# Will this change to a Trainium2 kernel pass its check?

The kernel runs 3 model parts in a row (switch, bloom560, glmedge) on the 8 cores of one Trainium2 chip. It is written with Tile and Bass and kept as a source tree under src/, which a build step joins into one file. The check builds it, runs it in the instruction-level simulator with the race detector on, and compares the outputs with a reference. The source before the change passes.

## The change

~~~diff
--- a/src/bloom560/attention.py
+++ b/src/bloom560/attention.py
@@ -7,7 +7,7 @@
     def __init__(self, k, projections):
         super().__init__(k)
         a, self.projections = k.a, projections
-        self.key, self.v = a.k2, a.v2
+        self.key, self.values = a.k2, a.v2
         self.s, self.p, self.pt, self.nat, self.negm, self.rec, self.back = a.s2, a.p2, a.pt2, a.nat2, a.negm2, a.rec2, a.ident
     def wait_for(self, c, *what):
         for m in what:
--- a/src/common/columns.py
+++ b/src/common/columns.py
@@ -10,13 +10,13 @@
     return bunch(k, [(k.a.six, k.a.six[i : i + 1, 0 : vec[name].shape[0]], vec[name].unsqueeze(0)) for i, name in enumerate(SIXES)])
 def load_rest(k):
     a, st, ins = k.a, k.stream, k.ins
-    got = [st.load(a.eight, a.eight[i : i + 1, :], ins[name][:].unsqueeze(0)) for i, name in enumerate(EIGHTS[:2])]
-    got.append(st.load(a.eight, a.eight[2:4, :], ins["glmedge_g_m"][:].rearrange("(h f) -> h f", h=2)))
-    got.append(st.load(a.sloperow, a.sloperow[0:1, :], ins["bloom560_slope"][:].unsqueeze(0)))
+    for i, name in enumerate(EIGHTS[:2]):
+        st.load(a.eight, a.eight[i : i + 1, :], ins[name][:].unsqueeze(0))
+    st.load(a.eight, a.eight[2:4, :], ins["glmedge_g_m"][:].rearrange("(h f) -> h f", h=2))
+    st.load(a.sloperow, a.sloperow[0:1, :], ins["bloom560_slope"][:].unsqueeze(0))
     for i, name in enumerate(ROWS):
         st.load(a.vrows, a.vrows[i : i + 1, :], ins[name][:].unsqueeze(0))
     st.load(a.vquads, a.vquads[0:8, :], ins[QUADS][:].rearrange("(c f) -> c f", c=8))
-    return got
 def put(k, out, at, rows, x, m=128):
     return k.nc.tensor.matmul(out[0:m, at : at + rows], x, k.a.ident[0:rows, 0:rows], start=True, stop=True)
 def turn_sixes(k, out):
--- a/src/common/softmax.py
+++ b/src/common/softmax.py
@@ -12,7 +12,7 @@
         i, n, at = i + m, n - m, at + 128 * m
     return pairs
 class Units:
-    key = v = s = p = pt = nat = negm = rec = back = None
+    key = values = s = p = pt = nat = negm = rec = back = None
     units = on_dve = ()
     def __init__(self, k):
         self.k, self.t, self.last = k, {}, len(self.units) - 1
@@ -76,7 +76,7 @@
             self.wait(nc.tensor, "sent", u - 8)
         if u == self.last:
             self.wait(nc.tensor, "sent", u - 7)
-        out, v, n = k.a.bank(bank)[:, 128 * place : 128 * place + 65], self.v[:].rearrange("p j h e -> p j (h e)"), self.units[u][2] // 128
+        out, v, n = k.a.bank(bank)[:, 128 * place : 128 * place + 65], self.values[:].rearrange("p j h e -> p j (h e)"), self.units[u][2] // 128
         for i, lo, hi, _ in self.halves(u):
             self.wait(nc.tensor, "copy", u, i)
             for j in range(lo, hi):
--- a/src/switch/attention.py
+++ b/src/switch/attention.py
@@ -6,15 +6,13 @@
     on_dve = (1, 3, 5, 7, 9)
     def __init__(self, k, tokens, ones, ready, late):
         super().__init__(k)
-        self.late = late
+        self.late, self.v1 = late, {}
         a = k.a
-        self.key, self.v = a.k1, a.v1
+        self.key, self.values = a.k1, a.v1
         self.s, self.p, self.pt, self.nat, self.negm, self.rec, self.back = a.s1, a.p1, a.pt1, a.nat1, a.negm1, a.rec1, a.flip
         self.tokens, self.ones, self.ready = tokens, ones, ready
-    def first_v(self):
-        qkv.project_v(self.k, 1, self.tokens, range(2))
-    def second_v(self):
-        self.v1 = qkv.values(self.k, 1, qkv.project_v(self.k, 1, self.tokens, range(2, 4)), self.ones)
+    def v(self, n):
+        self.v1[n] = qkv.values(self.k, n, qkv.project_v(self.k, n, self.tokens, range(4)), self.ones)
     def second_q(self):
         k = self.k
         tick = qkv.queries(k, 1, qkv.project(k, qkv.Q, 1, self.tokens), on_act=False)
@@ -27,11 +25,11 @@
         super().score(u)
     def turn(self, u, *only):
         if u == 1:
-            self.k.act.wait(self.k.nc.tensor, self.v1)
+            self.k.act.wait(self.k.nc.tensor, self.v1[1])
         super().turn(u, *only)
     def mix(self, u):
         if u == 0:
-            self.k.act.wait(self.k.nc.tensor, self.v1)
+            self.k.act.wait(self.k.nc.tensor, self.v1[1])
         super().mix(u)
     def send(self, first, n, on_act=False):
         for engine, tick in zip((self.k.nc.tensor, self.k.nc.vector, self.k.nc.scalar), (*self.late, self.late[1])):
@@ -52,7 +50,7 @@
         return spread(Shifted(k.a.mix1[64:128, :, :], half * 64), i, n, turned)
     def run(self):
         super().run({
-            (1, "score"): self.first_v, (2, "score"): self.second_v, (3, "score"): self.second_q, (6, "mix"): self.shared_q,
+            (0, "score"): lambda: self.v(0), (1, "score"): lambda: self.v(1), (3, "score"): self.second_q, (6, "mix"): self.shared_q,
         })
 class Shifted:
     def __init__(self, tile, at):
--- a/src/switch/sections.py
+++ b/src/switch/sections.py
@@ -11,9 +11,9 @@
     nc, a = k.nc, k.a
     with section(
         k, "switch_attention",
-        pe="ps ident zeros ones six eight sloperow x1all h1t w_raw qa1 qb1 k1 p1 pt1 v1 nat1 flip",
+        pe="ps ident zeros six x1all h1t w_raw qa1 qb1 k1 p1 pt1 v1 nat1 flip",
         act="ps x1all junk_s r1 colv h1t qf1 k1 v1 s1 negm1 p1 pt1 mix1",
-        dve="ps counti row16 colv ba2 bx2 x1all junk_v r1 h1t side k1 qf1 qa1 qb1 bias_a bias_b s1 negm1 pt1 rec1 nat1 mix1",
+        dve="ps counti row16 colv x1all junk_v r1 h1t side k1 qf1 qa1 qb1 bias_a bias_b s1 negm1 pt1 rec1 nat1 mix1",
         pool=constants.ALL + " w_raw six wext2 v1 mix1",
     ):
         got_s = columns.load_sixes(k)
@@ -24,7 +24,6 @@
         got_i = k.load_index()
         got_x = front.load_x(k, 0, 2) | front.load_x(k, 2, 2) | front.load_x(k, 4, 4)
         got_w = qkv.load_w(k)
-        got_r = columns.load_rest(k)
         k.pid, k.pid_sp = k.find(nc.vector, got_i), k.find(nc.sync, got_i)
         k.half, k.half_s, k.half_sp = k.pid % 2, k.find(nc.scalar, got_i) % 2, k.pid_sp % 2
         got_w = qkv.own_first(k, got_w, k.find(nc.gpsimd, got_i) % 2)
@@ -45,7 +44,7 @@
         load.load_own_tokens(k)
         route.load_gates(k)
         load.load_expert(k, "gate")
-        load.load_expert(k, "up")
+        columns.load_rest(k)
         for engine in (nc.scalar, nc.vector):
             k.dve.wait(engine, gain)
         for b in (1, 0, 2):
@@ -72,28 +71,23 @@
         for b in range(3):
             x.out(1, b)
         second_k = qkv.project(k, qkv.K, 1, x)
-        landed(nc.tensor, *got_r)
-        rest_turned = columns.turn_rest(k, a.bank(7))
         k.pool.wait(nc.vector, first)
         own = qkv.own(k, 0, queries)
-        columns.copy_rest(k, a.bank(7), rest_turned)
-        k.pool.wait(nc.tensor, got_w[qkv.V])
-        keys[0][0].wait(nc.tensor, keys[0][1])
-        first_v = qkv.project_v(k, 0, x, range(4))
         keys.append(qkv.keys(k, 1, second_k, on_act=True))
-        first_v = qkv.values(k, 0, first_v, ones)
         for ticket in got_b:
             nc.vector.wait_ge(*ticket)
-        attention.Attention(k, x, ones, {0: [*keys, (k.dve, own)], 1: [(k.act, first_v)]}, (late, zeros)).run()
+        k.pool.wait(nc.tensor, got_w[qkv.V])
+        attention.Attention(k, x, ones, {0: [*keys, (k.dve, own)]}, (late, zeros)).run()
 def dispatch(k):
     a = k.a
     with section(
         k, "switch_dispatch",
-        pe="ps ident selg compact xo got1 wo1 sel h1 zeros below mown owner mine ones split blocks nrowb",
+        pe="ps ident selg compact xo got1 wo1 sel h1 zeros below mown owner mine ones split blocks nrowb six eight sloperow",
         act="ps zeros junk_s rr h1",
-        dve="ps gown mown rank sel pos16 selg gall mall sums mine owner split nrow nrowb cnt row16 val compact count comb expand h1 rr",
+        dve="ps gown mown rank sel pos16 selg gall mall sums mine owner split nrow nrowb cnt row16 val compact count comb expand h1 rr colv ba2 bx2",
     ):
         rest(k, "mix1")
+        load.load_expert(k, "up")
         bloom_load.load_up(k, (0, 1))
         route.masks(k)
         route.sender(k)
@@ -104,9 +98,11 @@
         finished(k, k.act, "sent")
         finished(k, k.dve, "sent")
         resume(k)
-        warm(k, 6, 10)
+        rows = columns.turn_rest(k, a.bank(7)[:, 420:])
+        warm(k, 6, 6)
         route.gated(k)
         route.turn(k, route.receiver(k))
+        columns.copy_rest(k, a.bank(7)[:, 420:], rows)
 def expert(k):
     nc, a = k.nc, k.a
     with section(
~~~

## Review

The change moves the turn and copy of the rest columns and the up-projection load from switch_attention to switch_dispatch, puts the loads of the rest columns later within switch_attention, and reorders the value projections. What does src/switch/sections.py hold in its first part, around the section declarations and the order of loads?

~~~text
$ cat -n src/switch/sections.py | sed -n '1,80p'
1	from itertools import chain
2	from src.bloom560 import load as bloom_load
3	from src.bloom560 import prepare
4	from src.common import columns, constants
5	from src.common.norm import LN_EXP
6	from src.common.order import finished, section
7	from src.common.stream import landed, rest, resume
8	from src.common.warm import touch, warm
9	from src.switch import attention, experts, front, load, outproj, qkv, route
10	def attend(k):
11	    nc, a = k.nc, k.a
12	    with section(
13	        k, "switch_attention",
14	        pe="ps ident zeros ones six eight sloperow x1all h1t w_raw qa1 qb1 k1 p1 pt1 v1 nat1 flip",
15	        act="ps x1all junk_s r1 colv h1t qf1 k1 v1 s1 negm1 p1 pt1 mix1",
16	        dve="ps counti row16 colv ba2 bx2 x1all junk_v r1 h1t side k1 qf1 qa1 qb1 bias_a bias_b s1 negm1 pt1 rec1 nat1 mix1",
17	        pool=constants.ALL + " w_raw six wext2 v1 mix1",
18	    ):
19	        got_s = columns.load_sixes(k)
20	        nc.scalar.preload_act_table_set(LN_EXP)
21	        first = constants.begin(k)
22	        k.pool.wait(nc.tensor, first)
23	        warm(k, 3, 12)
24	        got_i = k.load_index()
25	        got_x = front.load_x(k, 0, 2) | front.load_x(k, 2, 2) | front.load_x(k, 4, 4)
26	        got_w = qkv.load_w(k)
27	        got_r = columns.load_rest(k)
28	        k.pid, k.pid_sp = k.find(nc.vector, got_i), k.find(nc.sync, got_i)
29	        k.half, k.half_s, k.half_sp = k.pid % 2, k.find(nc.scalar, got_i) % 2, k.pid_sp % 2
30	        got_w = qkv.own_first(k, got_w, k.find(nc.gpsimd, got_i) % 2)
31	        x = front.Tokens(k, got_x)
32	        for i in range(4):
33	            x.square(i)
34	            if i % 2:
35	                x.rstd(i // 2)
36	        nc.tensor.wait_ge(*got_s)
37	        sixes = columns.turn_sixes(k, a.bank(1))
38	        for i in range(4):
39	            x.scale(i)
40	            if i % 2:
41	                x.turn(i // 2)
42	        gain = columns.copy_sixes(k, a.bank(1), sixes)
43	        got_b = load.load_bias(k)
44	        load.load_out_projection(k)
45	        load.load_own_tokens(k)
46	        route.load_gates(k)
47	        load.load_expert(k, "gate")
48	        load.load_expert(k, "up")
49	        for engine in (nc.scalar, nc.vector):
50	            k.dve.wait(engine, gain)
51	        for b in (1, 0, 2):
52	            x.out(0, b)
53	        k.pool.wait(nc.tensor, got_w[qkv.K])
54	        first_k = qkv.project(k, qkv.K, 0, x)
55	        k.pool.wait(nc.tensor, got_w[qkv.Q])
56	        first_q = qkv.project(k, qkv.Q, 0, x)
57	        for i in range(4, 8):
58	            x.square(i)
59	        x.rstd(2)
60	        x.rstd(3)
61	        for i in range(4, 8):
62	            x.scale(i)
63	            if i % 2:
64	                x.turn(i // 2)
65	        k.dve.wait(nc.gpsimd, k.dve.n)
66	        ones = k.pool(nc.gpsimd.memset(a.v1[:, :, :, 64:65], 1.0))
67	        late = constants.build(k)
68	        zeros = k.pool(nc.gpsimd.memset(a.mix1[:], 0.0))
69	        bloom_load.load_qkv(k, prepare.zero(k))
70	        keys = [qkv.keys(k, 0, first_k, on_act=True)]
71	        queries = qkv.queries(k, 0, first_q, on_act=True)
72	        for b in range(3):
73	            x.out(1, b)
74	        second_k = qkv.project(k, qkv.K, 1, x)
75	        landed(nc.tensor, *got_r)
76	        rest_turned = columns.turn_rest(k, a.bank(7))
77	        k.pool.wait(nc.vector, first)
78	        own = qkv.own(k, 0, queries)
79	        columns.copy_rest(k, a.bank(7), rest_turned)
80	        k.pool.wait(nc.tensor, got_w[qkv.V])
~~~

Lines 27, 48 and 75 to 80 hold the rest loads, the up load and the turn with its landed wait. The rest loads fill eight, sloperow, vrows and vquads. What do load_rest, turn_rest and copy_rest in src/common/columns.py do, and which waits do they make?

~~~text
$ cat -n src/common/columns.py | sed -n '1,70p'
1	from src.common.arena import BF
2	from src.common.stream import bunch
3	SIXES, EIGHTS = ("bloom560_g_a", "bloom560_b_a", "switch_g_m", "switch_g_a"), ("bloom560_g_m", "bloom560_b_m", "glmedge_g_m", "glmedge_g_m")
4	EXT, EIGHT, SLOPE = 24, 36, 68
5	QUADS, ROWS = "bloom560_b_up", ("bloom560_b_q", "bloom560_b_k", "bloom560_b_v")
6	AT = {QUADS: 0} | {name: 32 + i for i, name in enumerate(ROWS)}
7	NT = 32 + len(ROWS)
8	def load_sixes(k):
9	    vec = {name: k.ins[name][:] for name in SIXES}
10	    return bunch(k, [(k.a.six, k.a.six[i : i + 1, 0 : vec[name].shape[0]], vec[name].unsqueeze(0)) for i, name in enumerate(SIXES)])
11	def load_rest(k):
12	    a, st, ins = k.a, k.stream, k.ins
13	    got = [st.load(a.eight, a.eight[i : i + 1, :], ins[name][:].unsqueeze(0)) for i, name in enumerate(EIGHTS[:2])]
14	    got.append(st.load(a.eight, a.eight[2:4, :], ins["glmedge_g_m"][:].rearrange("(h f) -> h f", h=2)))
15	    got.append(st.load(a.sloperow, a.sloperow[0:1, :], ins["bloom560_slope"][:].unsqueeze(0)))
16	    for i, name in enumerate(ROWS):
17	        st.load(a.vrows, a.vrows[i : i + 1, :], ins[name][:].unsqueeze(0))
18	    st.load(a.vquads, a.vquads[0:8, :], ins[QUADS][:].rearrange("(c f) -> c f", c=8))
19	    return got
20	def put(k, out, at, rows, x, m=128):
21	    return k.nc.tensor.matmul(out[0:m, at : at + rows], x, k.a.ident[0:rows, 0:rows], start=True, stop=True)
22	def turn_sixes(k, out):
23	    for i in range(6):
24	        last = put(k, out, 4 * i, 4, k.a.six[0:4, i:768:6])
25	    return k.pe(last)
26	def copy_sixes(k, out, tick):
27	    k.pe.wait(k.nc.vector, tick)
28	    return k.dve(k.nc.vector.tensor_copy(k.a.colv[:, 0:EXT], out[:, 0:EXT]))
29	def turn_rest(k, out):
30	    a = k.a
31	    for i in range(6):
32	        put(k, out, EXT + 2 * i, 2, a.six[0:2, 768 + i : 768 + i + 6 * 42 + 1 : 6], 43)
33	    for i in range(8):
34	        put(k, out, EIGHT + 4 * i, 4, a.eight[0:4, i::8])
35	    return k.pe(k.nc.tensor.matmul(out[:, SLOPE : SLOPE + 2], a.ones[0:1, :], a.sloperow[0:1, :], start=True, stop=True))
36	def copy_rest(k, out, tick):
37	    a, v = k.a, k.nc.vector
38	    k.pe.wait(v, tick)
39	    v.tensor_copy(a.colv[0:43, EXT:EIGHT], out[0:43, EXT:EIGHT])
40	    v.tensor_copy(a.bx2[0:43, :], out[0:43, EXT + 1 : EIGHT : 2])
41	    v.tensor_copy(a.ba2[:], a.colv[:, 1:EXT:4])
42	    return k.dve(v.tensor_copy(a.colv[:, EIGHT:], out[:, EIGHT : SLOPE + 2]))
43	def six(a, name, i):
44	    at = 4 * i + SIXES.index(name)
45	    return a.colv[:, at : at + 1]
46	def ext(a, name, i):
47	    at = EXT + 2 * i + SIXES.index(name)
48	    return a.colv[0:43, at : at + 1]
49	def eight(a, name, i, half=0):
50	    at = EIGHT + 4 * i + EIGHTS.index(name) + half
51	    return a.colv[:, at : at + 1]
52	def slope(a, head):
53	    return a.colv[:, SLOPE + head : SLOPE + head + 1]
54	def turn(k, out):
55	    a, t, n, out = k.a, k.nc.tensor, len(ROWS), out.bitcast(BF)
56	    for i in range(4):
57	        t.transpose(out[:, 8 * i : 8 * i + 8], a.vquads[0:8, i::4], a.ident[0:8, 0:8])
58	    return t.transpose(out[:, 32:NT], a.vrows[0:n, :], a.ident[0:n, 0:n])
59	def turned(a, name, i=0):
60	    return a.cols[:, AT[name] + i : AT[name] + i + 1]
~~~

turn_rest reads six, eight, sloperow, ident and ones; the change removes the landed wait. What do rest, resume, landed and load in src/common/stream.py wait for, and in which queue order?

~~~text
$ cat -n src/common/stream.py | sed -n '1,80p'
1	RING = 8
2	class Stream:
3	    def __init__(self, tc):
4	        self.queue = tc.nc.sync
5	        self.ring = [tc.alloc_semaphore(f"load{i}") for i in range(RING)]
6	        self.next, self.counts, self.done = 0, [0] * RING, {}
7	    def reset(self):
8	        self.counts, self.done = [0] * RING, {}
9	    def load(self, tensor, out, in_):
10	        i = self.next
11	        self.next = (i + 1) % RING
12	        sem = self.ring[i]
13	        if self.counts[i]:
14	            self.queue.wait_ge(sem, self.counts[i])
15	        self.queue.dma_start(out=out, in_=in_).then_inc(sem, 16)
16	        self.counts[i] += 16
17	        self.done.setdefault((sem, self.counts[i]), []).append(tensor[:])
18	        return sem, self.counts[i]
19	def bunch(k, loads):
20	    for _, out, in_ in loads:
21	        k.nc.scalar.dma_start(out=out, in_=in_).then_inc(k.bunch, 16)
22	    ticket = k.bunch, 16 * len(loads)
23	    k.stream.done.setdefault(ticket, []).extend(tensor[:] for tensor, _, _ in loads)
24	    return ticket
25	def landed(engine, *tickets):
26	    for sem, count in tickets:
27	        engine.wait_ge(sem, count)
28	def rest(k, name):
29	    k.stream.load(getattr(k.a, name), k.a.first_column(name)[0:1, :], k.ins["bloom560_b_o"][0:1].unsqueeze(0))
30	def resume(k):
31	    k.act.wait(k.stream.queue, k.act.n)
32	    k.dve.wait(k.stream.queue, k.dve.n)
~~~

What do section and finished in src/common/order.py guarantee for a tile that a section lists under an engine?

~~~text
$ cat -n src/common/order.py | sed -n '1,80p'
1	from contextlib import contextmanager
2	class Counter:
3	    def __init__(self, tc, name, engine):
4	        self.sem, self.engine, self.n = tc.alloc_semaphore(name), engine, 0
5	        self.seen = {}
6	    def __call__(self, ins, by=1):
7	        ins.then_inc(self.sem, by)
8	        self.n += by
9	        return self.n
10	    def wait(self, engine, tick):
11	        if tick > self.seen.get(engine, 0):
12	            engine.wait_ge(self.sem, tick)
13	            self.seen[engine] = tick
14	    def reset(self):
15	        self.n, self.seen = 0, {}
16	def finished(k, counter, *names):
17	    k.early.setdefault((counter.sem, counter.n), []).extend(getattr(k.a, x)[:] for x in names)
18	@contextmanager
19	def section(k, name, **uses):
20	    counters = dict(pe=k.pe, act=k.act, dve=k.dve, pool=k.pool)
21	    for c in counters.values():
22	        c.reset()
23	    k.stream.reset()
24	    k.early, done = {}, {}
25	    with k.tc.tile_critical(name=name, done=done):
26	        yield
27	        for which, names in uses.items():
28	            c = counters[which]
29	            assert c.n, (name, which)
30	            done.setdefault((c.sem, c.n), []).extend(getattr(k.a, x)[:] for x in names.split())
31	        for key, tensors in (*k.early.items(), *k.stream.done.items()):
32	            done.setdefault(key, []).extend(tensors)
~~~

Attention was changed to call v(0) and v(1) inside the score steps. What order do qkv.project_v, qkv.values, keys and queries use, and which PSUM banks hold VALUES in src/switch/qkv.py?

~~~text
$ cat -n src/switch/qkv.py | sed -n '1,75p'
1	import concourse.bass as bass
2	from src.common.kernel import ACTF
3	from src.switch.config import KT
4	Q, K, V = range(3)
5	def natural(half):
6	    return half.rearrange("p (i t q) -> p t q i", i=4, q=32)
7	def tiles(half, back=False):
8	    x = half.rearrange("p (t u) -> p t u", t=4)
9	    return (x[:, :, ::-1] if back else x).rearrange("p t (q i) -> p t q i", i=4)
10	def load_w(k):
11	    a, ins = k.a, k.ins
12	    return {m: k.stream.load(a.w_raw, a.w_raw[:, m, :, :], ins[f"switch_w_{'qkv'[m]}"][:, :].rearrange("(p k) c -> p k c", p=128)) for m in (K, Q, V)}
13	def own_first(k, got, half):
14	    g, w, ticks = k.nc.gpsimd, k.a.w_raw, {}
15	    for m in (K, Q, V):
16	        g.wait_ge(*got[m])
17	        ticks[m] = k.pool(g.tensor_copy(w[:, m, :, 0:64], w[:, m, :, bass.ds(half * 128, 64)]))
18	    return ticks
19	def heads(k, m, t):
20	    return k.a.w_raw[:, m, t, 0:128]
21	def project(k, m, n, tokens):
22	    nc, a = k.nc, k.a
23	    for t in range(KT):
24	        tokens.wait(nc.tensor, "out", n, t)
25	        last = nc.tensor.matmul(a.bank({Q: 6, K: 2}[m] + n), heads(k, m, t), a.h1t[:, t, 512 * n : 512 * n + 512], start=t == 0, stop=t == KT - 1)
26	    return k.pe(last)
27	def keys(k, n, projected, on_act):
28	    nc, out, in_ = k.nc, tiles(k.a.k1[:, 512 * n : 512 * n + 512]), natural(k.a.bank(2 + n))
29	    eng, c, copy = (nc.scalar, k.act, nc.scalar.copy) if on_act else (nc.vector, k.dve, nc.vector.tensor_copy)
30	    k.pe.wait(eng, projected)
31	    return c, c(copy(out, in_))
32	def queries(k, n, projected, on_act):
33	    nc, out, in_ = k.nc, tiles(k.a.qf1[:, 512 * n : 512 * n + 512], back=True), natural(k.a.bank(6 + n))
34	    eng, c = (nc.scalar, k.act) if on_act else (nc.vector, k.dve)
35	    k.pe.wait(eng, projected)
36	    return c, c(eng.activation(out, in_, ACTF.Copy, scale=0.125) if on_act else eng.tensor_scalar_mul(out, in_, 0.125))
37	def own(k, n, ready):
38	    cols = slice(512 * n, 512 * n + 512)
39	    ready[0].wait(k.nc.vector, ready[1])
40	    return k.dve(k.nc.vector.tensor_scalar_mul(k.a.qa1[:, cols], k.a.qf1[:, cols], k.a.side[:, 0:1]))
41	def shared(k):
42	    return k.dve(k.nc.vector.tensor_scalar_mul(k.a.qb1[:], k.a.qf1[:, bass.ds(k.half * 512, 512)], k.a.side[:, 1:2]))
43	VALUES = (2, 5)
44	def project_v(k, n, tokens, parts):
45	    nc, a = k.nc, k.a
46	    for i in parts:
47	        at = 512 * n + 128 * i
48	        for t in range(KT):
49	            tokens.wait(nc.tensor, "out", n, t)
50	            last = nc.tensor.matmul(a.bank(VALUES[n])[:, 128 * i : 128 * i + 128], a.h1t[:, t, at : at + 128], heads(k, V, t), start=t == 0, stop=t == KT - 1)
51	    return k.pe(last)
52	def values(k, n, projected, ones):
53	    a, s = k.a, k.nc.scalar
54	    k.pe.wait(s, projected)
55	    k.pool.wait(s, ones)
56	    return k.act(s.copy(a.v1[:, 4 * n : 4 * n + 4, :, 0:64], a.bank(VALUES[n]).rearrange("p (i h c) -> p i h c", i=4, h=2)))
~~~

What are the hooks and waits of src/switch/attention.py around score, turn, mix, send and run, so that the new order of v(0) and v(1) can be traced?

~~~text
$ cat -n src/switch/attention.py | sed -n '1,75p'
1	import concourse.bass as bass
2	from src.common.softmax import Units, spread
3	from src.switch import qkv
4	class Attention(Units):
5	    units = [(0, i, 1024) for i in range(8)] + [(1, i, 1024) for i in range(4)]
6	    on_dve = (1, 3, 5, 7, 9)
7	    def __init__(self, k, tokens, ones, ready, late):
8	        super().__init__(k)
9	        self.late = late
10	        a = k.a
11	        self.key, self.v = a.k1, a.v1
12	        self.s, self.p, self.pt, self.nat, self.negm, self.rec, self.back = a.s1, a.p1, a.pt1, a.nat1, a.negm1, a.rec1, a.flip
13	        self.tokens, self.ones, self.ready = tokens, ones, ready
14	    def first_v(self):
15	        qkv.project_v(self.k, 1, self.tokens, range(2))
16	    def second_v(self):
17	        self.v1 = qkv.values(self.k, 1, qkv.project_v(self.k, 1, self.tokens, range(2, 4)), self.ones)
18	    def second_q(self):
19	        k = self.k
20	        tick = qkv.queries(k, 1, qkv.project(k, qkv.Q, 1, self.tokens), on_act=False)
21	        self.ready[4] = [(k.dve, qkv.own(k, 1, tick))]
22	    def shared_q(self):
23	        self.ready[8] = [(self.k.dve, qkv.shared(self.k))]
24	    def score(self, u):
25	        for counter, tick in self.ready.get(u, ()):
26	            counter.wait(self.k.nc.tensor, tick)
27	        super().score(u)
28	    def turn(self, u, *only):
29	        if u == 1:
30	            self.k.act.wait(self.k.nc.tensor, self.v1)
31	        super().turn(u, *only)
32	    def mix(self, u):
33	        if u == 0:
34	            self.k.act.wait(self.k.nc.tensor, self.v1)
35	        super().mix(u)
36	    def send(self, first, n, on_act=False):
37	        for engine, tick in zip((self.k.nc.tensor, self.k.nc.vector, self.k.nc.scalar), (*self.late, self.late[1])):
38	            self.k.pool.wait(engine, tick)
39	        super().send(first, n, on_act)
40	    def q(self, head, tile):
41	        return (self.k.a.qb1 if head else self.k.a.qa1)[:, 128 * tile : 128 * tile + 128]
42	    def bias(self, head, tile, n):
43	        table, at = (self.k.a.bias_b, 128 * (3 - tile)) if head else (self.k.a.bias_a, 128 * (7 - tile))
44	        return table[:, at : at + n]
45	    def weights(self, p, j):
46	        return p[:, 512 * (j // 4) + j % 4 : 512 * (j // 4) + 512 : 4]
47	    def sent(self, g, i, n, turned, on_act):
48	        k = self.k
49	        if g < 2:
50	            return spread(k.a.mix1[0:64, :, 64 * g : 64 * g + 64], i, n, turned)
51	        half = k.half_s if on_act else k.half
52	        return spread(Shifted(k.a.mix1[64:128, :, :], half * 64), i, n, turned)
53	    def run(self):
54	        super().run({
55	            (1, "score"): self.first_v, (2, "score"): self.second_v, (3, "score"): self.second_q, (6, "mix"): self.shared_q,
56	        })
57	class Shifted:
58	    def __init__(self, tile, at):
59	        self.tile, self.at = tile, at
60	    def __getitem__(self, key):
61	        rows, receivers, columns = key
62	        return self.tile[rows, receivers, bass.ds(self.at + columns.start, columns.stop - columns.start)]
63	    def rearrange(self, pattern, **sizes):
64	        return self.tile[:, :, bass.ds(self.at, 64)].rearrange(pattern, **sizes)
~~~

Which banks and waits do score, turn and mix in src/common/softmax.py use?

~~~text
$ cat -n src/common/softmax.py | sed -n '1,80p'
1	from src.common.arena import BF
2	from src.common.kernel import ACTF, ALU
3	from src.common.warm import warm
4	COLUMNS = (slice(0, 65), slice(65, 130))
5	def spread(half, i, n, turned):
6	    if n == 4:
7	        return [(half.rearrange("p s (b j) -> p b s j", b=2), turned.rearrange("p (b s j) -> p b s j", b=2, s=8))]
8	    pairs, at = [], 0
9	    while n:
10	        m, b, s = 2 - i % 2 if n > 1 else 1, i // 2, 4 * (i % 2)
11	        pairs.append((half[:, s : s + 4 * m, 32 * b : 32 * b + 32], turned[:, at : at + 128 * m].rearrange("p (s j) -> p s j", j=32)))
12	        i, n, at = i + m, n - m, at + 128 * m
13	    return pairs
14	class Units:
15	    key = v = s = p = pt = nat = negm = rec = back = None
16	    units = on_dve = ()
17	    def __init__(self, k):
18	        self.k, self.t, self.last = k, {}, len(self.units) - 1
19	    def wait(self, engine, *key):
20	        counter, tick = self.t[key]
21	        counter.wait(engine, tick)
22	    def place(self, u):
23	        return self.units[u][1] % 4
24	    def mixed(self, u):
25	        return (6 + u // 4 % 2 if u < self.last else 7 - u // 4 % 2), self.place(u)
26	    def halves(self, u):
27	        n = self.units[u][2] // 128
28	        mid = (n + 1) // 2 if u == self.last else n
29	        return [(i, lo, hi, bank) for i, lo, hi, bank in ((0, 0, mid, 4 + u % 2), (1, mid, n, 0)) if lo < hi]
30	    def score(self, u):
31	        k, nc, (head, tile, n) = self.k, self.k.nc, self.units[u]
32	        if u >= 2:
33	            self.wait(nc.tensor, "max", u - 2)
34	        out = k.a.bank(2 * (u % 2), 2)
35	        for x in range(0, n, 512):
36	            last = nc.tensor.matmul(out[:, x : min(n, x + 512)], self.q(head, tile), self.key[:, x : min(n, x + 512)], start=True, stop=True)
37	        self.t["score", u] = k.pe, k.pe(last)
38	    def maximum(self, u):
39	        k, v, (head, tile, n) = self.k, self.k.nc.vector, self.units[u]
40	        self.wait(v, "score", u)
41	        if u >= 2:
42	            self.wait(v, "exp", u - 2, 0)
43	        self.t["max", u] = k.dve, k.dve(v.tensor_tensor_reduce(
44	            out=self.s[:, u % 2, 0:n], in0=k.a.bank(2 * (u % 2), 2)[:, 0:n], in1=self.bias(head, tile, n), scale=-1.0, scalar=3.0e38,
45	            op0=ALU.add, op1=ALU.min, accum_out=self.negm[:, u : u + 1],
46	        ))
47	    def exp(self, u):
48	        k, s = self.k, self.k.nc.scalar
49	        self.wait(s, "max", u)
50	        if u >= 2:
51	            self.wait(s, "turn", u - 2, 0)
52	        for i, lo, hi, _ in self.halves(u):
53	            x = slice(128 * lo, 128 * hi)
54	            self.t["exp", u, i] = k.act, k.act(s.activation(self.p[:, u % 2, x], self.s[:, u % 2, x], ACTF.Exp, bias=self.negm[:, u : u + 1], scale=-1.0))
55	    def turn(self, u, only=slice(None)):
56	        k, nc = self.k, self.k.nc
57	        for i, lo, hi, bank in self.halves(u)[only]:
58	            self.wait(nc.tensor, "exp", u, i)
59	            if u >= 2:
60	                self.wait(nc.tensor, *(("max", u - 1) if i else ("copy", u - 2, 0)))
61	            for j in range(lo, hi):
62	                last = nc.tensor.transpose(k.a.bank(bank, dtype=BF)[:, 128 * (j - lo) : 128 * (j - lo) + 128], self.weights(self.p[:, u % 2, :], j), k.a.ident[:])
63	            self.t["turn", u, i] = k.pe, k.pe(last)
64	    def copy(self, u):
65	        k, nc = self.k, self.k.nc
66	        on_dve = u in self.on_dve or u == self.last
67	        eng, c, copy = (nc.vector, k.dve, nc.vector.tensor_copy) if on_dve else (nc.scalar, k.act, nc.scalar.copy)
68	        for i, lo, hi, bank in self.halves(u):
69	            self.wait(eng, "turn", u, i)
70	            if u >= 2 and not i:
71	                self.wait(eng, "mix", u - 2)
72	            self.t["copy", u, i] = c, c(copy(self.pt[:, u % 2, 128 * lo : 128 * hi], k.a.bank(bank, dtype=BF)[:, 0 : 128 * (hi - lo)]))
73	    def mix(self, u):
74	        k, nc, (bank, place), taken = self.k, self.k.nc, self.mixed(u), COLUMNS[self.units[u][0]]
75	        if u % 4 == 0 and u >= 8:
76	            self.wait(nc.tensor, "sent", u - 8)
77	        if u == self.last:
78	            self.wait(nc.tensor, "sent", u - 7)
79	        out, v, n = k.a.bank(bank)[:, 128 * place : 128 * place + 65], self.v[:].rearrange("p j h e -> p j (h e)"), self.units[u][2] // 128
80	        for i, lo, hi, _ in self.halves(u):
~~~

Hazards so far: (a) v(0) writes bank 2 that score(1) writes, with no ready[1] wait on the copy; (b) eight and sloperow landing without landed. In which order does Units.run call the hooks and score?

~~~text
$ cat -n src/common/softmax.py | sed -n '80,140p'
80	        for i, lo, hi, _ in self.halves(u):
81	            self.wait(nc.tensor, "copy", u, i)
82	            for j in range(lo, hi):
83	                last = nc.tensor.matmul(out, self.pt[:, u % 2, 128 * j : 128 * j + 128], v[:, j, taken], start=j == 0, stop=j == n - 1)
84	        self.t["mix", u] = k.pe, k.pe(last)
85	    def places(self, first, n):
86	        lo = min(self.mixed(u)[1] for u in range(first, first + n))
87	        return slice(lo, lo + n)
88	    def normalize(self, first, n):
89	        k, v, at = self.k, self.k.nc.vector, self.places(first, n)
90	        out = k.a.bank(self.mixed(first)[0]).rearrange("p (u e) -> p u e", u=4)[:, at, :]
91	        self.wait(v, "mix", first + n - 1)
92	        k.dve.wait(v, k.dve(v.reciprocal(self.rec[:, at], out[:, :, 64])))
93	        self.t["nat", first] = k.dve, k.dve(v.tensor_tensor(self.nat[:, at, :], out[:, :, 0:64], self.rec[:, at].unsqueeze(2).broadcast_to([128, n, 64]), op=ALU.mult))
94	    def send(self, first, n, on_act=False):
95	        k, nc, at, head = self.k, self.k.nc, self.places(first, n), self.units[first][0]
96	        self.wait(nc.tensor, "nat", first)
97	        turned = k.a.bank(self.mixed(first)[0], dtype=BF)[0:64, 0:512]
98	        for u in range(at.start, at.stop):
99	            last = nc.tensor.transpose(turned[:, 128 * u : 128 * u + 128], self.nat[:, u, :], self.back[:])
100	        eng, c = (nc.scalar, k.act) if on_act else (nc.vector, k.dve)
101	        k.pe.wait(eng, k.pe(last))
102	        for out, in_ in self.sent(first // 4, at.start, n, turned[:, 128 * at.start : 128 * at.stop], on_act):
103	            last = self.deliver(eng, head, out, in_, on_act)
104	        self.t["sent", first] = c, c(last)
105	    def deliver(self, eng, head, out, in_, on_act):
106	        return eng.copy(out, in_) if on_act else eng.tensor_copy(out, in_)
107	    def run(self, beside):
108	        n = self.last + 1
109	        for step in range(n):
110	            at = lambda place: beside[step, place]() if (step, place) in beside else None
111	            self.score(step)
112	            self.maximum(step)
113	            if step >= 1:
114	                self.exp(step - 1)
115	            at("score")
116	            if step >= 2:
117	                self.turn(step - 2)
118	                self.copy(step - 2)
119	            at("turn")
120	            if step >= 3:
121	                self.mix(step - 3)
122	            at("mix")
123	            if step % 4 == 3 and step >= 7:
124	                self.normalize(step - 7, 4)
125	            if step % 4 == 0 and step >= 8:
126	                self.send(step - 8, 4)
127	        self.exp(n - 1)
128	        self.turn(n - 2)
129	        self.copy(n - 2)
130	        self.turn(n - 1, slice(0, 1))
131	        self.mix(n - 3)
132	        self.turn(n - 1, slice(1, 2))
133	        self.copy(n - 1)
134	        warm(self.k, 1, 1)
135	        self.send(n - 8, 4, on_act=True)
136	        self.mix(n - 2)
137	        self.normalize(n - 4, 3)
138	        self.mix(n - 1)
139	        self.send(n - 4, 3, on_act=True)
140	        self.normalize(n - 1, 1)
~~~

Units.run calls score(0), then the hook v(0) (new: writes bank 2, copied by ACT), then score(1), which writes banks 2 and 3 with no wait at line 32 and no ready[1]: hazard (a) appears open. Still to be read are Tokens.wait, which project_v calls on PE, and the users of bank 5 before v(1). What does the out step in src/switch/front.py wait for, and which banks are in TURNED?

~~~text
$ cat -n src/switch/front.py | sed -n '1,66p'
1	from src.common.arena import BF
2	from src.common.columns import six
3	from src.common.kernel import ACTF
4	from src.common.norm import mean_square
5	from src.switch.config import D, EPS, KT
6	TURNED = (0, 4, 5)
7	ON_ACT = (1, 3, 4, 5)
8	def load_x(k, first, n):
9	    half, i = first // 4, first % 4
10	    x = k.ins["switch_x"][512 * half : 512 * half + 512, :].rearrange("(p i) f -> p i f", i=4)
11	    return dict.fromkeys(range(first, first + n), k.stream.load(k.a.x1all, k.a.x1all[:, first : first + n, :], x[:, i : i + n, :]))
12	class Tokens:
13	    def __init__(self, k, got):
14	        self.k, self.got, self.ticks, self.squared = k, got, {}, {}
15	    def wait(self, engine, *key):
16	        counter, tick = self.ticks[key]
17	        counter.wait(engine, tick)
18	    def square(self, i):
19	        nc, a = self.k.nc, self.k.a
20	        eng, c, junk = (nc.scalar, self.k.act, a.junk_s) if i in ON_ACT else (nc.vector, self.k.dve, a.junk_v)
21	        eng.wait_ge(*self.got[i])
22	        if eng in self.squared:
23	            c.wait(eng, self.squared[eng])
24	        self.squared[eng] = c(mean_square(nc, eng, junk[:], a.x1all[:, i, :], D, a.r1[:, i : i + 1]))
25	        self.ticks["square", i] = c, self.squared[eng]
26	    def rstd(self, j):
27	        a, s, act = self.k.a, self.k.nc.scalar, self.k.act
28	        r = a.r1[:, 2 * j : 2 * j + 2]
29	        for i in (2 * j, 2 * j + 1):
30	            self.wait(s, "square", i)
31	        act.wait(s, act(s.activation(r, r, ACTF.Ln, bias=EPS)))
32	        self.ticks["rstd", j] = act, act(s.activation(r, r, ACTF.Exp, scale=-0.5))
33	    def scale(self, i):
34	        x, v = self.k.a.x1all[:, i, :], self.k.nc.vector
35	        self.wait(v, "rstd", i // 2)
36	        self.ticks["scale", i] = self.k.dve, self.k.dve(v.tensor_scalar_mul(x, x, self.k.a.r1[:, i : i + 1]))
37	    def turn(self, j):
38	        a, nc, n = self.k.a, self.k.nc, j // 2
39	        for i in (2 * j, 2 * j + 1):
40	            self.wait(nc.tensor, "scale", i)
41	        for c in range(KT):
42	            if j == 2:
43	                self.wait(nc.tensor, "out", 0, c | 1)
44	            for i in (2 * j, 2 * j + 1):
45	                at = 512 * (c % 2) + 128 * (i % 4)
46	                last = nc.tensor.transpose(a.bank(TURNED[c // 2], dtype=BF)[:, at : at + 128], a.x1all[:, i, c::KT], a.ident[:])
47	            if j % 2 and c % 2:
48	                self.ticks["turned", n, c // 2] = self.k.pe, self.k.pe(last)
49	    def out(self, n, b):
50	        a, nc = self.k.a, self.k.nc
51	        eng, counter = (nc.scalar, self.k.act) if b == 1 else (nc.vector, self.k.dve)
52	        self.wait(eng, "turned", n, b)
53	        for c in (2 * b, 2 * b + 1):
54	            out, in_, g = a.h1t[:, c, 512 * n : 512 * n + 512], a.bank(TURNED[b], dtype=BF)[:, 512 * (c % 2) :][:, 0:512], six(a, "switch_g_a", c)
55	            self.ticks["out", n, c] = counter, counter(eng.activation(out, in_, ACTF.Copy, scale=g) if b == 1 else eng.tensor_scalar_mul(out, in_, g))
~~~

Hazard (b) is still open. It rests on how Tile orders tile_critical sections: the landing of eight and sloperow is recorded in the done table of switch_attention. Which lines in docs explain done and the entry waits of a tile_critical body on earlier DMA loads?

~~~text
$ grep -rnE 'done=|done\[|tile_critical.*(enter|entry|done|wait)' docs/trainium-docs/programming-models
(library or docs, not printed)
~~~

02-tile.md lines 118 to 160 cover the sections; by line 118 Tile does not order the instructions of one tile_critical body against each other, so hazard (a) is left to the kernel's own waits. Line 149 and later bear on hazard (b): does a later section's first use of eight and sloperow wait for the done keys?

~~~text
$ cat -n docs/trainium-docs/programming-models/02-tile.md | sed -n '116,166p'
(library or docs, not printed)
~~~

02-tile.md line 153 answers hazard (b): after a section with done=, Tile holds code whose access depends on that section's use of a tile in the table until the value recorded for the tile. stream.done puts eight and sloperow in the table under their loads, so the PE reads in switch_dispatch are covered. Hazard (a) stays open on PE: between project_v for v(0) and score(1) no wait for the ACT copy of bank 2 was found.

## Verdict

1. The change moves the projection of the first 512 V tokens into the hook (0, "score"), drops the ready entry for unit 1, and moves the rest columns and the up load.
2. VALUES = (2, 5) (qkv.py line 43): v(0) makes PE write bank 2, and ACT copies it to v1 (line 56). score(1) writes banks 2 and 3 (softmax.py line 34).
3. Before, ready[1] = [(k.act, first_v)] made PE wait for that copy (attention.py lines 25 and 26).
4. Now ready holds unit 0; softmax.py line 32 waits from unit 2 on, and the v1[1] waits stand in turn(1) and mix(0), after score(1) (lines 107 to 121). Tokens.wait in project_v concerns "out" ticks. Tile does not order the instructions of one body against each other (02-tile.md line 118). PE therefore can overwrite bank 2 during the ACT read.
5. Bank 2 before v(0): score(0) waits for both keys copies: closed. Bank 5: Tokens.wait "out" before v(1), turn(1) waits for v1[1]: closed.
6. Rest loads: stream.done lists eight and sloperow, Tile adds the wait in dispatch: closed.
7. The risk in step 4 weighs most: an unordered PE write and ACT read of bank 2.

Forecast: data race.

## The check

~~~text
tile_stack_switch_bloom560_glmedge.py: 40 modules, 1772 lines
E   concourse.bass_interp.WorkerRaceCondition: Worker process crashed during simulation: 1 (exit code 1), 2 (exit code 1), 3 (exit code 1), 4 (exit code 1), 5 (exit code 1), 6 (exit code 1), 7 (exit code 1), 8 (exit code 1)
E   Worker 1 raised bass_rust.PsumBankConflict: PSUM bank conflict (core 0): Activation READ(ps) and the earlier PE WRITE(ps) both use PSUM bank 2, partitions 0-31, and nothing orders them: the earlier instruction is PE instruction #111 and engine Activation is only synchronized with PE instructions through #110. Two engines may not access one 2048-byte PSUM bank within the same 32-partition quadrant at the same time, reads included and whether or not their bytes overlap (here partitions 0-127 on PE and 0-127 on Activation): the bank is one single-ported RAM per partition and the hardware does not arbitrate. On trn2 the NEFF runs to completion and NRT reports TRAINIUM_NC_ERROR_TYPE_PSUM_COLLISION (NRT_EXEC_COMPLETED_WITH_ERR, code 1004), a colliding read can return corrupted data and a colliding Activation or DVE write is mostly dropped; measured for every pairing of a PE write, an Activation read or write and a DVE read or write in one block, clean across quadrants and across banks. Order the two with a semaphore wait, or put them on different banks. (neuron-cc's scheduler fences su
E   Prior Instruction I-640 :  PE Matmult out=[dt.float32@ps_set+1024:[[4096, 128], [1, 512]]] in=[dt.bfloat16@timed_kernel/k1_125_set:[[1024, 128], [1, 512]], dt.bfloat16@timed_kernel/qa1_124_set+128:[[1024, 128], [1, 128]]] start_tensor_calc=True stop_tensor_calc=True tile_size=(128, 128) tile_position=(0, 0)  layer=timed_kernel
E   Current Instruction I-639 : ACT TensorCopy wait:S[pool]>=7 out=[dt.bfloat16@timed_kernel/v1_126_set:[[1040, 128], [65, 8], [1, 64]]] in=[dt.float32@ps_set+1024:[[4096, 128], [1, 512]]]  update:S[act]++1 layer=timed_kernel
E   Prior WRITE AP: PhysicalAccessPattern(ap=[[4096, 128], [1, 512]], offset=1024, dtype=dt.float32, dynamic_ap_info=None, memref='ps', memsetref='ps_set', shape_register=None, bass_ap=None)
E   Current READ AP: PhysicalAccessPattern(ap=[[4096, 128], [1, 512]], offset=1024, dtype=dt.float32, dynamic_ap_info=None, memref='ps', memsetref='ps_set', shape_register=None, bass_ap=None)
E   Prior Instruction Traceback:
E     File "test_sim_stack_switch_bloom560_glmedge.py", line 1161, in test_tile_stack_switch_bloom560_glmedge
E       _rtest()
E     File "test_sim_stack_switch_bloom560_glmedge.py", line 867, in test_tile_stack_switch_bloom560_glmedge
E       _ret = tile_stack_switch_bloom560_glmedge_kernel(tc, ins, outs)
E     File "src/main.py:29, in tile_stack_switch_bloom560_glmedge_kernel
E       schedule__run(k)
E     File "src/schedule.py:12, in schedule__run
E       switch_sections__attend(k)
E     File "src/switch/sections.py:80, in switch_sections__attend
E       switch_attention__Attention(k, x, ones, {0: [*keys, (k.dve, own)]}, (late, zeros)).run()
E     File "src/switch/attention.py:52, in run
E       super().run({
E     File "src/common/softmax.py:111, in run
E       self.score(step)
E     File "src/switch/attention.py:25, in score
E       super().score(u)
E     File "src/common/softmax.py:36, in score
E       last = nc.tensor.matmul(out[:, x : min(n, x + 512)], self.q(head, tile), self.key[:, x : min(n, x + 512)], start=True, stop=True)
E   Current Instruction Traceback:
E     File "test_sim_stack_switch_bloom560_glmedge.py", line 1161, in test_tile_stack_switch_bloom560_glmedge
E       _rtest()
E     File "test_sim_stack_switch_bloom560_glmedge.py", line 867, in test_tile_stack_switch_bloom560_glmedge
E       _ret = tile_stack_switch_bloom560_glmedge_kernel(tc, ins, outs)
E     File "src/main.py:29, in tile_stack_switch_bloom560_glmedge_kernel
E       schedule__run(k)
E     File "src/schedule.py:12, in schedule__run
E       switch_sections__attend(k)
E     File "src/switch/sections.py:80, in switch_sections__attend
E       switch_attention__Attention(k, x, ones, {0: [*keys, (k.dve, own)]}, (late, zeros)).run()
E     File "src/switch/attention.py:52, in run
E       super().run({
E     File "src/common/softmax.py:115, in run
E       at("score")
...
E       self.v1[n] = switch_qkv__values(self.k, n, switch_qkv__project_v(self.k, n, self.tokens, range(4)), self.ones)
E     File "src/switch/qkv.py:56, in switch_qkv__values
E       return k.act(s.copy(a.v1[:, 4 * n : 4 * n + 4, :, 0:64], a.bank(switch_qkv__VALUES[n]).rearrange("p (i h c) -> p i h c", i=4, h=2)))
E   (The other workers' errors are in this exception's `raised`, and on stderr.)
1 failed
~~~

## Finding the cause

The check confirmed it: PE WRITE by score(1) and the ACT copy of v(0) use PSUM bank 2 unordered. Bank 4 is a candidate for VALUES[0], since turn(0) writes it after exp(0), behind the ACT copy. Which lines in src/ use bank 4 or the VALUES constant, so that a move to bank 4 opens no conflict?

~~~text
$ grep -rnE 'VALUES|TURNED|bank\(4|4 \+ u % 2|bank\(' src
src/bloom560/mlp.py:9:        bank = a.bank(3 + g % 4)
src/bloom560/front.py:25:        zt = a.bank(2 + i, dtype=BF)[:, 0:384]
src/bloom560/outproj.py:42:        zt = a.bank(bank, dtype=BF).rearrange("p (i t) -> p i t", t=128)
src/bloom560/attention.py:1:from src.bloom560.qkv import K, Q, TURNED, V, Projection
src/bloom560/attention.py:20:            self.wait_for(1, TURNED)
src/bloom560/attention.py:28:            self.wait_for(u // 8, TURNED)
src/bloom560/prepare.py:38:    pe.wait(v, pe(columns.turn(k, a.bank(7))))
src/bloom560/prepare.py:39:    cols = dve(v.tensor_copy(a.cols[:], a.bank(7).bitcast(BF)[:, 0 : columns.NT]))
src/bloom560/prepare.py:43:        out = a.bank(7)[:, m : m + 1]
src/bloom560/prepare.py:51:    dve.wait(v, dve(v.tensor_tensor(a.bias2[:, 0:3], a.bank(7)[:, 0:3], a.cols[:, at : at + 3], op=ALU.add)))
src/bloom560/qkv.py:4:Q, K, V, TURNED = range(4)
src/bloom560/qkv.py:13:        bank, z = a.bank(self.banks[m]), self.z.rearrange("p r k (b j) -> p k b r j", b=2)
src/bloom560/qkv.py:20:        cols, bank, head_a, head_b = slice(512 * c, 512 * c + 512), a.bank(self.banks[m]), slice(0, 64), slice(64, 128)
src/bloom560/qkv.py:37:        vt = a.bank(self.banks[TURNED], dtype=BF)[:, 0:512]
src/bloom560/qkv.py:42:        self.ticks[TURNED] = [(k.act, k.act(nc.scalar.copy(out, vt.rearrange("p (i h e) -> p i h e", i=4, h=2))))]
src/switch/experts.py:9:        outs = {t: a.bank(bank)[:, 256 * (t % 2) : 256 * (t % 2) + SLOTS] for t in tiles}
src/switch/experts.py:28:        out, cols = a.bank((6, 5, 4, 7)[m % 4]), slice(m, None, FT)
src/switch/experts.py:49:        first, second = a.bank(low)[:, 0 : hi - lo], a.bank(high)[:, 0 : hi - lo]
src/switch/experts.py:70:            out = a.bank(banks[h])[:, (hi - lo) * h * (lo > 0) : (hi - lo) * (h * (lo > 0) + 1)]
src/switch/experts.py:78:            k.act(nc.scalar.copy(a.back[:, :, lo:hi], a.bank(3).rearrange("p (h f) -> p h f", h=2)))
src/switch/fallback.py:9:    turned = a.bank(2, dtype=BF)[:, 0:768]
src/switch/fallback.py:16:    nc, a, ins, out = k.nc, k.a, k.ins, k.a.bank(3)
src/switch/sections.py:36:        sixes = columns.turn_sixes(k, a.bank(1))
src/switch/sections.py:41:        gain = columns.copy_sixes(k, a.bank(1), sixes)
src/switch/sections.py:101:        rows = columns.turn_rest(k, a.bank(7)[:, 420:])
src/switch/sections.py:105:        columns.copy_rest(k, a.bank(7)[:, 420:], rows)
src/switch/route.py:11:    nc, a, v, dve, ps = k.nc, k.a, k.nc.vector, k.dve, k.a.bank(7)
src/switch/route.py:22:    nc, a, v, dve, pe, ps = k.nc, k.a, k.nc.vector, k.dve, k.pe, k.a.bank(7)
src/switch/route.py:68:    bank = a.bank(7, dtype=BF)
src/switch/front.py:6:TURNED = (0, 4, 5)
src/switch/front.py:46:                last = nc.tensor.transpose(a.bank(TURNED[c // 2], dtype=BF)[:, at : at + 128], a.x1all[:, i, c::KT], a.ident[:])
src/switch/front.py:54:            out, in_, g = a.h1t[:, c, 512 * n : 512 * n + 512], a.bank(TURNED[b], dtype=BF)[:, 512 * (c % 2) :][:, 0:512], six(a, "switch_g_a", c)
src/switch/qkv.py:25:        last = nc.tensor.matmul(a.bank({Q: 6, K: 2}[m] + n), heads(k, m, t), a.h1t[:, t, 512 * n : 512 * n + 512], start=t == 0, stop=t == KT - 1)
src/switch/qkv.py:28:    nc, out, in_ = k.nc, tiles(k.a.k1[:, 512 * n : 512 * n + 512]), natural(k.a.bank(2 + n))
src/switch/qkv.py:33:    nc, out, in_ = k.nc, tiles(k.a.qf1[:, 512 * n : 512 * n + 512], back=True), natural(k.a.bank(6 + n))
src/switch/qkv.py:43:VALUES = (2, 5)
src/switch/qkv.py:50:            last = nc.tensor.matmul(a.bank(VALUES[n])[:, 128 * i : 128 * i + 128], a.h1t[:, t, at : at + 128], heads(k, V, t), start=t == 0, stop=t == KT - 1)
src/switch/qkv.py:56:    return k.act(s.copy(a.v1[:, 4 * n : 4 * n + 4, :, 0:64], a.bank(VALUES[n]).rearrange("p (i h c) -> p i h c", i=4, h=2)))
src/common/warm.py:3:    out = k.a.bank(bank) if isinstance(bank, int) else bank
src/common/warm.py:9:        nc.tensor.matmul(k.a.bank(bank)[0:1, 0:1], column(name), k.a.zeros[:, 0:1], start=True, stop=True)
(58 lines in all)
~~~

In the changed src/switch/sections.py, which PE and ACT work stands between the last out of the tokens and Attention.run, so that the readers of bank 4 are known to have been awaited by PE?

~~~text
$ cat -n src/switch/sections.py | sed -n '46,84p'
46	        load.load_expert(k, "gate")
47	        columns.load_rest(k)
48	        for engine in (nc.scalar, nc.vector):
49	            k.dve.wait(engine, gain)
50	        for b in (1, 0, 2):
51	            x.out(0, b)
52	        k.pool.wait(nc.tensor, got_w[qkv.K])
53	        first_k = qkv.project(k, qkv.K, 0, x)
54	        k.pool.wait(nc.tensor, got_w[qkv.Q])
55	        first_q = qkv.project(k, qkv.Q, 0, x)
56	        for i in range(4, 8):
57	            x.square(i)
58	        x.rstd(2)
59	        x.rstd(3)
60	        for i in range(4, 8):
61	            x.scale(i)
62	            if i % 2:
63	                x.turn(i // 2)
64	        k.dve.wait(nc.gpsimd, k.dve.n)
65	        ones = k.pool(nc.gpsimd.memset(a.v1[:, :, :, 64:65], 1.0))
66	        late = constants.build(k)
67	        zeros = k.pool(nc.gpsimd.memset(a.mix1[:], 0.0))
68	        bloom_load.load_qkv(k, prepare.zero(k))
69	        keys = [qkv.keys(k, 0, first_k, on_act=True)]
70	        queries = qkv.queries(k, 0, first_q, on_act=True)
71	        for b in range(3):
72	            x.out(1, b)
73	        second_k = qkv.project(k, qkv.K, 1, x)
74	        k.pool.wait(nc.vector, first)
75	        own = qkv.own(k, 0, queries)
76	        keys.append(qkv.keys(k, 1, second_k, on_act=True))
77	        for ticket in got_b:
78	            nc.vector.wait_ge(*ticket)
79	        k.pool.wait(nc.tensor, got_w[qkv.V])
80	        attention.Attention(k, x, ones, {0: [*keys, (k.dve, own)]}, (late, zeros)).run()
81	def dispatch(k):
82	    a = k.a
83	    with section(
84	        k, "switch_dispatch",
~~~

The lines showed that PE waits for "out" 1 in project(K, 1) at sections.py line 73 before Attention.run, so ACT, the reader of bank 4 at front.py lines 51 to 54, has finished. Does VALUES[0] = 4 remove the conflict without a new PE wait?

The message names PSUM bank 2: ACT TensorCopy I-639 (qkv.values, src/switch/qkv.py line 56) reads it while PE Matmult I-640 (score(1), src/common/softmax.py line 36) writes it. The change moved project_v(0) into the hook (0, "score"), behind score(0), and dropped the entry for unit 1 from ready, which had made PE wait for the copy. score(u) waits for "max" from u = 2 on, so score(1) writes banks 2 and 3 right after v(0) filled bank 2 = VALUES[0]. Bank 4 is free at that point: project(K, 1) made PE wait for "out" 1, and turn(0), which writes bank 4 (softmax.py line 29), waits for exp(0), which ACT issues behind the copy of v(0).

~~~diff
--- a/src/switch/qkv.py
+++ b/src/switch/qkv.py
@@ -40,7 +40,7 @@
     return k.dve(k.nc.vector.tensor_scalar_mul(k.a.qa1[:, cols], k.a.qf1[:, cols], k.a.side[:, 0:1]))
 def shared(k):
     return k.dve(k.nc.vector.tensor_scalar_mul(k.a.qb1[:], k.a.qf1[:, bass.ds(k.half * 512, 512)], k.a.side[:, 1:2]))
-VALUES = (2, 5)
+VALUES = (4, 5)
 def project_v(k, n, tokens, parts):
     nc, a = k.nc, k.a
     for i in parts:
~~~

The bank 2 conflict should be gone, since score(1) and v(0) no longer share a bank, and turn(0) follows the ACT copy of bank 4 through exp(0). The check likely passes; a further fault in the moved loads or in bank 7 of dispatch is the remaining uncertainty.

~~~text
tile_stack_switch_bloom560_glmedge.py: 40 modules, 1772 lines
Relative error of output 0 in the simulator: 4.142e-03
Relative error of output 1 in the simulator: 6.884e-03
Relative error of output 2 in the simulator: 8.045e-03
1 passed
~~~

## Why

The change puts the projection of the first 512 V tokens into the hook (0, "score") of src/switch/attention.py and drops the unit 1 entry of ready. PE then fills PSUM bank 2, VALUES[0] in src/switch/qkv.py, and issues score(1), which writes banks 2 and 3, with no wait for the ACT copy into v1. The first run raised PsumBankConflict between that copy and the score(1) matmul. With VALUES = (4, 5) as the single edit the check passed, the moved loads and the bank 7 turn left in place, so the runs isolate the choice of bank.

In these versions the bank of the first V half held where PE's next write to it waited for the ACT copy (ready[1], bank 2) or for exp(0) issued behind that copy (turn(0), bank 4), and failed where score(1) wrote bank 2 without such a wait.

Read before the verdict: src/switch/sections.py:1-80, src/common/columns.py:1-70, src/common/stream.py:1-80, src/common/order.py:1-80, src/switch/qkv.py:1-75, src/switch/attention.py:1-75, src/common/softmax.py:1-80, src/common/softmax.py:80-140, src/switch/front.py:1-66, docs/trainium-docs/programming-models/02-tile.md:116-166.
